# Will this change to a Trainium2 kernel pass its check?

The kernel runs 3 model parts in a row (opt350, modernb, gemma1b) on the 8 cores of one Trainium2 chip. It is written with Tile and Bass and kept as a source tree under src/, which a build step joins into one file. The check builds it, runs it in the instruction-level simulator with the race detector on, and compares the outputs with a reference. The source before the change passes.

## The change

~~~diff
--- a/src/common/exchange.py
+++ b/src/common/exchange.py
@@ -87,30 +87,6 @@
     with cx.tc.collective(replica_groups=CHIP, shared_outs=slots, sems=7, alternate_barrier_sems=True) as cc:
         yield Four(cx, cc)
     cx.in_order()
-class Pair:
-    def __init__(self, cx, cc):
-        self.cx, self.cc, self.sent = cx, cc, 0
-    def send(self, tiles, halves):
-        here, read = self.cc.sems[self.sent], self.cc.sems[-1]
-        self.sent += 1
-        self.cx.in_order()
-        for arm in self.cx.tc.SwitchCoreId(POOL, n=128):
-            pieces = halves(arm.logical % 2)
-            mask = get_dma_mask_from_physical(arm.pa.phys, arm.pa.phys ^ 1)
-            assert mask == 0xFFFF
-            for piece in pieces:
-                self.cc.remote_dma(piece, piece, remote_sem=here, pid=arm.pa.pnc ^ 1, routing_id=arm.pa.rid,
-                                   dma_engine_mask=mask, local_sem=read)
-            self.cc.wait_inc(read, 16 * len(pieces), acquire_for_writing=tiles)
-        self.cc.wait_inc(here, 16 * len(pieces), acquire=tiles)
-        self.cx.in_order()
-@contextmanager
-def pair(cx, tiles, sends):
-    with cx.tc.collective(replica_groups=CHIP, shared_outs=tiles, sems=sends + 1, alternate_barrier_sems=True) as cc:
-        yield Pair(cx, cc)
-        cx.in_order()
-        cc.wait_entry_barrier(synchronizes=tiles)
-    cx.in_order()
 def rank_on_chip(arm, rank):
     phys = logical_to_physical_core_id(arm.logical - arm.logical % 8 + rank, arm.node_id_4, trn_type="TRN2")
     return PhysicalAddress.from_phys(phys), get_dma_mask_from_physical(arm.pa.phys, phys)
--- a/src/gemma1b/layer.py
+++ b/src/gemma1b/layer.py
@@ -35,15 +35,15 @@
         g.w[name] = g.w.get(name, []) + m
 def key_weights(cx, g, m, t, sent):
     modernb_plan.load(cx, m, 3, [sent])
+    values(cx, g, 1, [t.wo_free])
 def clear(cx, g, t):
     cache.clear_values(cx, g, [t.wo_free])
 def turn_rest(cx, g):
     cache.turn_keys(cx, g, cx.dve, cx.act)
 def attention_weights(cx, g, m, t, sent):
-    cx.sp.see(sent)
+    modernb_plan.load(cx, m, 4, [sent])
     split(cx, g, [(f"w{x}", (*plan.rows(cx, f"w_{x}", getattr(g, f"w{x}")), [t.up_free, t.down_free])) for x in "vqk"],
           [("wgate", x) for x in plan.share(cx, g, "wgate", [t.down_free])])
-    values(cx, g, 1, [t.wo_free])
     values(cx, g, 0, g.keys_turned)
 def last_weights(cx, g, m, mark):
     wo, src = plan.rows(cx, "w_o", g.wo[:])
--- a/src/modernb/layer.py
+++ b/src/modernb/layer.py
@@ -30,9 +30,6 @@
 def slots(cx, m):
     with section(cx, "modernb_slots"):
         bands.clear_slots(cx, m)
-def loaded(cx, m, group):
-    with section(cx, "modernb_shared"):
-        cx.pool.see(*(m.w[name] for name in plan.SHARED[group]))
 def weights(cx, m, batch, after):
     plan.load(cx, m, batch, after)
 def keys(cx, m, y0, ready, between, meanwhile):
--- a/src/modernb/plan.py
+++ b/src/modernb/plan.py
@@ -55,25 +55,13 @@
     t.y1 = m.place("m_y1", "act", 1024, [OWN, D])
     t.y1T = m.place("m_y1T", "act", 2560, [128, KT, 16])
     t.yT = m.place("m_yT", "act", 29152, [128, KT, OWN])
-    m.expose(*t.kv, t.first, t.last, t.mine, t.y1, t.wk, t.wv, t.wq, cx.down)
+    m.expose(*t.kv, t.first, t.last, t.mine, t.y1)
     return t
-SHARED = ("wk", "wv", "wq"), ("wgate", "wup")
-BATCHES = ((), SHARED[0], SHARED[1], ("wo", "wdown"))
-def half(t, name, parity):
-    tile = getattr(t, name)
-    return tile[:, parity * KT // 2:(parity + 1) * KT // 2, :]
+BATCHES = ((), (("wk", 0, 6), ("wv", 0, 6)), (("wq", 0, 6), ("wgate", 0, 4)),
+           (("wgate", 4, 6), ("wup", 0, 6)), (("wo", 0, 6), ("wdown", 0, 9),))
 def load(cx, t, batch, after=()):
-    for name in BATCHES[batch]:
+    for name, lo, hi in BATCHES[batch]:
         src = cx.ins[f"modernb_w_{name[1:]}"][:, :].rearrange("(j p) n -> p j n", p=128)
-        if name in SHARED[0] + SHARED[1]:
-            own = lambda rank: (half(t, name, rank % 2), src[:, rank % 2 * KT // 2:(rank % 2 + 1) * KT // 2, :])
-            t.w[name] = cx.stream.load_by_rank(own, after)
-        else:
-            t.w[name] = cx.stream.load(getattr(t, name)[:, :, :], src, after)
+        t.w[name] = t.w.get(name, []) + cx.stream.load(getattr(t, name)[:, lo:hi, :], src[:, lo:hi, :], after)
         after = ()
-def own_pieces(t, group, parity):
-    return [half(t, name, parity)[:, j, at:at + 384] for name in SHARED[group] for j in range(KT // 2)
-            for at in range(0, getattr(t, name).shape[2], 384)]
-def tensors(cx, t, group):
-    return [x[:] for x in ((t.wk, t.wv, t.wq), (cx.down,))[group]]
 
--- a/src/opt350/layer.py
+++ b/src/opt350/layer.py
@@ -59,7 +59,7 @@
     with section(cx, "opt350_up_own", cx.sp, by_lanes=[t.hidT]):
         cx.pe.see(*t.x1)
         t.hid_own = hidden_own(cx, t, t.w)
-        loads(t.hid_own[-1])
+        loads(t.hid_own[3])
 def peers(cx, t, idle):
     with section(cx, "opt350_peers", by_lanes=[t.hidT]):
         idle()
--- a/src/schedule.py
+++ b/src/schedule.py
@@ -45,15 +45,10 @@
             peers.send(tokens[h], [flat(t.x1T[:, 4 * h:4 * h + 4, :])] * 3)
     opt.up_own(cx, t, lambda sent: (gemma.keys(cx, g, 0, [sent, t.east_free]), gemma.keys(cx, g, 1, [t.wo_free]),
                                     modernb.weights(cx, m, 2, [])))
-    shared = [modernb_plan.tensors(cx, m, group) for group in (0, 1)]
-    with exchange.pair(cx, shared[0] + shared[1], 2) as mate:
-        opt.peers(cx, t, lambda: gemma.clear(cx, g, t))
+    opt.peers(cx, t, lambda: gemma.clear(cx, g, t))
     peers.send(sums[0], [flat(x) for x in t.part_out[0]])
     opt.peers_rest(cx, t)
     peers.send(sums[1], [flat(x) for x in t.part_out[1]])
-    for group in (0, 1):
-        modernb.loaded(cx, m, group)
-        mate.send(shared[group], lambda parity: modernb_plan.own_pieces(m, group, parity))
     modernb.slots(cx, m)
     pieces = lambda x: [flat(x[:, 6 * h:6 * h + 6, :]) for h in (0, 1)]
     links = {-2: ([flat(m.kv[0])], [flat(m.last)]), -1: (pieces(m.kv[1]), pieces(m.mine)),
~~~

## Review

The change removes the pairwise weight exchange, and each core loads all of the modernb weights itself, in new batches. This look asks how modernb/plan.py places wk, wv, wq, wgate, wup, wo and wdown, and at which offsets.

~~~text
$ cat -n src/modernb/plan.py | sed -n '1,80p'
1	from types import SimpleNamespace
2	from src.common.arena import F32
3	from src.modernb.config import D, EDGE, FF, HALF, HT, KT, OWN, WIN
4	def place(cx):
5	    m = cx.mem
6	    t = SimpleNamespace(w={})
7	    t.wk = m.place("m_wk", "west", 0, [128, KT, D])
8	    t.wv = m.place("m_wv", "west", 9216, [128, KT, D])
9	    t.wq = m.place("m_wq", "west", 18432, [128, KT, D])
10	    view = lambda tile, lo, tiles, n: tile[:, lo:lo + tiles * n].rearrange("p (j c) -> p j c", j=tiles)
11	    cx.down = m.place("down", "down", 0, [128, 2 * KT * FF])
12	    cx.low = m.place("low", "west", 27648, [128, (KT + HT) * D])
13	    t.wo, t.wdown = view(cx.low, 0, KT, D), view(cx.low, KT * D, HT, D)
14	    t.wgate, t.wup = view(cx.down, 0, KT, FF), view(cx.down, KT * FF, KT, FF)
15	    t.mask = m.place("m_mask", "const", 7488, [128, WIN])
16	    t.maskT = m.place("m_maskT", "const", 7840, [HALF, 2, OWN])
17	    t.sel = m.place("m_sel", "const", 8032, [12, KT, HALF])
18	    t.cosT = m.place("m_cosT", "const", 9088, [128, OWN], F32)
19	    t.sinT = m.place("m_sinT", "const", 9280, [128, OWN], F32)
20	    t.rot = m.place("m_rot", "const", 9472, [128, 128])
21	    t.sign = m.place("m_sign", "const", 9728, [128, 1], F32)
22	    t.kv = [m.place(f"m_kv{i}", "act", 17408 + 1280 * i, [128, 2 * KT, (EDGE, OWN, OWN, EDGE)[i]]) for i in range(4)]
23	    t.first = m.place("m_first", "act", 15360, [128, 2 * KT, EDGE])
24	    t.last = m.place("m_last", "act", 15872, [128, 2 * KT, EDGE])
25	    t.h = m.place("m_h", "act", 0, [96, D])
26	    t.hT = m.place("m_hT", "act", 1536, [128, KT, OWN])
27	    t.kb = m.place("m_kb", "act", 2112, [128, KT, OWN])
28	    t.k1 = m.place("m_k1", "act", 2688, [128, KT, OWN], F32)
29	    t.k2 = m.place("m_k2", "act", 3840, [128, KT, OWN], F32)
30	    t.qb = m.place("m_qb", "act", 4992, [128, KT, OWN])
31	    t.q1 = m.place("m_q1", "act", 5568, [128, KT, OWN], F32)
32	    t.q2 = m.place("m_q2", "act", 6720, [128, KT, OWN], F32)
33	    t.mine = m.place("m_mine", "act", 7936, [128, 2 * KT, OWN])
34	    t.qT = m.place("m_qT", "act", 9088, [128, KT, OWN])
35	    t.win = m.place("m_win", "act", 9728, [128, 2 * KT, WIN])
36	    t.turns = m.place("m_turns", "act", 34880, [16, 2, 3, 128])
37	    t.turnrows = m.place("m_turnrows", "act", 36416, [16, 2, 96])
38	    t.v = m.place("m_v", "act", 31 * 1024, [HALF, 2, 12, 65])
39	    t.pT = m.place("m_pT", "act", 22528, [HALF, 12 * 96 + 64])
40	    t.mix = m.place("m_mix", "act", 24960, [128, KT, 64])
41	    t.mixT = m.place("m_mixT", "act", 25728, [128, KT, OWN])
42	    t.neg = m.place("m_neg", "act", 14080, [128, KT], F32)
43	    t.shift = m.place("m_shift", "act", 14112, [128, KT, 2])
44	    t.aug = m.place("m_aug", "act", 27712, [12, 2, KT, OWN])
45	    t.rsum = m.place("m_rsum", "act", 14080, [128, KT], F32)
46	    t.xT = m.place("m_xT", "act", 26752, [128, KT, OWN])
47	    t.c = m.place("m_c", "act", 25216, [128, KT, OWN], F32)
48	    t.cg = m.place("m_cg", "act", 3840, [128, KT, OWN], F32)
49	    t.vb = m.place("m_vb", "act", 2112, [128, KT, OWN])
50	    t.sqb = m.place("m_sqb", "act", 2688, [128, KT, OWN])
51	    t.wide = m.place("m_wide", "act", 27392, [128, OWN], F32)
52	    t.h2T = m.place("m_h2T", "act", 28576, [128, KT, OWN])
53	    t.gelu = m.place("m_gelu", "act", 27712, [128, HT, OWN])
54	    t.hidT = m.place("m_hidT", "act", 0, [128, HT, OWN])
55	    t.y1 = m.place("m_y1", "act", 1024, [OWN, D])
56	    t.y1T = m.place("m_y1T", "act", 2560, [128, KT, 16])
57	    t.yT = m.place("m_yT", "act", 29152, [128, KT, OWN])
58	    m.expose(*t.kv, t.first, t.last, t.mine, t.y1, t.wk, t.wv, t.wq, cx.down)
59	    return t
60	SHARED = ("wk", "wv", "wq"), ("wgate", "wup")
61	BATCHES = ((), SHARED[0], SHARED[1], ("wo", "wdown"))
62	def half(t, name, parity):
63	    tile = getattr(t, name)
64	    return tile[:, parity * KT // 2:(parity + 1) * KT // 2, :]
65	def load(cx, t, batch, after=()):
66	    for name in BATCHES[batch]:
67	        src = cx.ins[f"modernb_w_{name[1:]}"][:, :].rearrange("(j p) n -> p j n", p=128)
68	        if name in SHARED[0] + SHARED[1]:
69	            own = lambda rank: (half(t, name, rank % 2), src[:, rank % 2 * KT // 2:(rank % 2 + 1) * KT // 2, :])
70	            t.w[name] = cx.stream.load_by_rank(own, after)
71	        else:
72	            t.w[name] = cx.stream.load(getattr(t, name)[:, :, :], src, after)
73	        after = ()
74	def own_pieces(t, group, parity):
75	    return [half(t, name, parity)[:, j, at:at + 384] for name in SHARED[group] for j in range(KT // 2)
76	            for at in range(0, getattr(t, name).shape[2], 384)]
77	def tensors(cx, t, group):
78	    return [x[:] for x in ((t.wk, t.wv, t.wq), (cx.down,))[group]]
~~~

The lines place m_wk, m_wv, m_wq at 0, 9216, 18432 and low at 27648 of region west, and down at 0 of region down. This look asks in which order src/schedule.py calls the loads and what runs between them.

~~~text
$ cat -n src/schedule.py | sed -n '1,80p'
1	from src.common import exchange
2	from src.common.arena import BF, F32
3	from src.common.consts import build_consts32, place_consts
4	from src.common.core import Core
5	from src.common.rings import Side
6	from src.common.section import section
7	from src.gemma1b import layer as gemma
8	from src.gemma1b import plan as gemma_plan
9	from src.modernb import layer as modernb
10	from src.modernb import plan as modernb_plan
11	from src.opt350 import layer as opt
12	from src.opt350 import plan as opt_plan
13	def gathered(cx, name, rows, width):
14	    tile = cx.nc.dram_tensor(name, [8 * rows, width], BF)
15	    return tile, [tile[r * rows:(r + 1) * rows, :] for r in range(1, 8)]
16	def store(cx, out, own, tile, rows):
17	    cx.nc.sync.dma_start(out=out[0:rows, :], in_=own[:])
18	    cx.nc.sync.dma_start(out=out[rows:8 * rows, :], in_=tile[rows:8 * rows, :], cond=cx.sp.pid == 0, max_dma_last_dim=4096)
19	def run(tc, ins, outs):
20	    nc = tc.nc
21	    cx = Core(tc, ins, outs)
22	    cx.side = Side(cx.duos[3])
23	    cx.stat = cx.mem.place("stat", "const", 7168, [128, 64], F32)
24	    place_consts(cx)
25	    t, m, g = opt_plan.place(cx), modernb_plan.place(cx), gemma_plan.place(cx)
26	    y0_in, y0_slots = gathered(cx, "y0_in", 96, 1024)
27	    y1_in, y1_slots = gathered(cx, "y1_in", 48, 768)
28	    acc = cx.duos[3]
29	    flat = lambda x: x[:, :, :].rearrange("p a c -> p (a c)")
30	    with exchange.alltoall(cx, t.heads, lambda r: t.mixT[:, 96 * r:96 * r + 96]) as heads:
31	        with section(cx, "opt350_heads"):
32	            opt.begin(cx, t, lambda: modernb.tables(cx, m), lambda: gemma_plan.load_gain(cx, g))
33	            modernb.begin(cx, m)
34	            build_consts32(cx)
35	            gemma.begin(cx, g)
36	            opt.heads(cx, t)
37	        heads.send()
38	    tokens = [[flat(t.x1P[h][:, d, :, :]) for d in range(3)] for h in (0, 1)]
39	    sums = [[flat(x) for x in half] for half in t.part_in]
40	    with exchange.four(cx, tokens[0] + tokens[1] + sums[0] + sums[1]) as peers:
41	        modernb.constants(cx, m, lambda: opt.open_project(cx, t), lambda spare: opt.spread_gains(cx, t, spare), lambda sent: (
42	            t.w.update(cx.stream.run(opt_plan.down_loads(cx, t, 1), [sent])), modernb.weights(cx, m, 1, [])))
43	        opt.project(cx, t)
44	        for h in (0, 1):
45	            peers.send(tokens[h], [flat(t.x1T[:, 4 * h:4 * h + 4, :])] * 3)
46	    opt.up_own(cx, t, lambda sent: (gemma.keys(cx, g, 0, [sent, t.east_free]), gemma.keys(cx, g, 1, [t.wo_free]),
47	                                    modernb.weights(cx, m, 2, [])))
48	    shared = [modernb_plan.tensors(cx, m, group) for group in (0, 1)]
49	    with exchange.pair(cx, shared[0] + shared[1], 2) as mate:
50	        opt.peers(cx, t, lambda: gemma.clear(cx, g, t))
51	    peers.send(sums[0], [flat(x) for x in t.part_out[0]])
52	    opt.peers_rest(cx, t)
53	    peers.send(sums[1], [flat(x) for x in t.part_out[1]])
54	    for group in (0, 1):
55	        modernb.loaded(cx, m, group)
56	        mate.send(shared[group], lambda parity: modernb_plan.own_pieces(m, group, parity))
57	    modernb.slots(cx, m)
58	    pieces = lambda x: [flat(x[:, 6 * h:6 * h + 6, :]) for h in (0, 1)]
59	    links = {-2: ([flat(m.kv[0])], [flat(m.last)]), -1: (pieces(m.kv[1]), pieces(m.mine)),
60	             1: (pieces(m.kv[2]), pieces(m.mine)), 2: ([flat(m.kv[3])], [flat(m.first)])}
61	    with exchange.neighbours(cx, links):
62	        opt.down_own(cx, t, lambda sent: gemma.key_weights(cx, g, m, t, sent), lambda: gemma.turn_waiting(cx, g),
63	                     lambda: gemma.turn_norming(cx, g))
64	        modernb.keys(cx, m, t.y0, t.y0_marks, lambda: gemma.turn_between(cx, g), lambda: opt.rest(cx, t))
65	    with exchange.from_zero(cx, g.got[:], [g.pack[:, r, :] for r in range(8)]):
66	        with section(cx, "modernb_to_gemma1b"):
67	            modernb.queries(cx, m, lambda: gemma.turn_rest(cx, g), lambda sent: gemma.attention_weights(cx, g, m, t, sent))
68	            modernb.windows(cx, m, acc)
69	            modernb.attention(cx, m, acc)
70	            modernb.feed(cx, m, acc, lambda: gemma.small(cx, g, m))
71	            gemma.tokens(cx, g, m)
72	    modernb.out(cx, m, acc)
73	    with exchange.gather(cx, g.x2all[:].rearrange("p r j c -> p r (j c)"), g.x2[:].rearrange("p j c -> p (j c)"),
74	                         "R p c -> S p R c", [y0_slots, y1_slots]) as x2:
75	        gemma.attention(cx, g)
76	    x2.send()
77	    x2.send_rows([t.y0[:], m.y1[:]])
78	    x2.finish()
79	    quarter = [slice(288 * q, 288 * q + 288) for q in range(4)]
80	    with exchange.to_zero(cx, [[g.parts[16 * r:16 * r + 16, cut] for cut in quarter] for r in range(1, 8)],
~~~

Batches 1 and 2 load with no wait list of their own in src/schedule.py lines 42 and 47; gemma keys, issued beside batch 2, wait on sent, east_free and wo_free. This look asks which batches and waits src/gemma1b/layer.py uses.

~~~text
$ cat -n src/gemma1b/layer.py | sed -n '1,80p'
1	from concourse import mybir
2	from src.common.section import section
3	from src.common.ahead import load_table, warm
4	from src.common.arms import on_rank_zero
5	from src.common.power import Sqrt
6	from src.gemma1b import attention as att
7	from src.gemma1b import cache, plan
8	from src.gemma1b.finish import finish, residual
9	from src.gemma1b.heads import heads, new_value
10	from src.gemma1b.heads import project as project_tokens
11	from src.gemma1b.mlp import choose, down, hidden, shares
12	from src.gemma1b.project import project
13	from src.modernb import plan as modernb_plan
14	Exp = mybir.ActivationFunctionType.Exp
15	Gelu = mybir.ActivationFunctionType.Gelu_apprx_tanh
16	def begin(cx, g):
17	    g.shared = shares(cx, g)
18	def keys(cx, g, s, after):
19	    g.staged[s] = cx.stream.load(*plan.cache(cx, "k", s, g.kst[s][:]), after=after)
20	def values(cx, g, s, after=()):
21	    g.values += cx.stream.load(*plan.cache(cx, "v", s, g.v[:, s, 0:17, :]), after=after)
22	def turn_waiting(cx, g):
23	    cache.turn_keys(cx, g, cx.dve)
24	def turn_norming(cx, g):
25	    for _ in range(2):
26	        cache.turn_keys(cx, g, cx.act, cx.act)
27	    g.pending = cache.start_turn(cx, g, cx.act, cx.act)
28	def turn_between(cx, g):
29	    cache.finish_turn(cx, g, g.pending)
30	AHEAD = 6
31	LATE = 14
32	def split(cx, g, zero, others):
33	    marks = cx.stream.split([load for _, load in zero], [load for _, load in others])
34	    for (name, _), m in zip([*zero, *others], marks):
35	        g.w[name] = g.w.get(name, []) + m
36	def key_weights(cx, g, m, t, sent):
37	    modernb_plan.load(cx, m, 3, [sent])
38	def clear(cx, g, t):
39	    cache.clear_values(cx, g, [t.wo_free])
40	def turn_rest(cx, g):
41	    cache.turn_keys(cx, g, cx.dve, cx.act)
42	def attention_weights(cx, g, m, t, sent):
43	    cx.sp.see(sent)
44	    split(cx, g, [(f"w{x}", (*plan.rows(cx, f"w_{x}", getattr(g, f"w{x}")), [t.up_free, t.down_free])) for x in "vqk"],
45	          [("wgate", x) for x in plan.share(cx, g, "wgate", [t.down_free])])
46	    values(cx, g, 1, [t.wo_free])
47	    values(cx, g, 0, g.keys_turned)
48	def last_weights(cx, g, m, mark):
49	    wo, src = plan.rows(cx, "w_o", g.wo[:])
50	    share = lambda name, *args, **kw: [(name, x) for x in plan.share(cx, g, name, *args, **kw)]
51	    split(cx, g, [("wo", (wo, src, LATE * [mark])), *share("wgate", [], zero=True), *share("wup", [], zero=True),
52	                  *share("wdown", [], zero=True)],
53	          [("wo", (wo, src, [m.kv_used])), *share("wup", [m.up_free]), *share("wdown", [m.picked], 0, AHEAD)])
54	def small(cx, g, m):
55	    cx.pool.see(m.h2_mark)
56	    cache.clear_new(cx, g)
57	    cache.gains(cx, g)
58	def tokens(cx, g, m):
59	    work = lambda: heads(cx, g, m.y1T, project_tokens(cx, g, g.w, m.y1T, [m.picked]))
60	    mark, _ = on_rank_zero(cx, (cx.pe, cx.act, cx.dve), work)
61	    last_weights(cx, g, m, mark)
62	def attention(cx, g):
63	    with section(cx, "gemma1b_attention"):
64	        load_table(cx, Exp)
65	        q = g.got[:, 0:16].rearrange("p (f h c) -> p f h c", f=2, h=4)
66	        k, v = (g.got[:, at:at + 4].rearrange("p (f c) -> p f c", f=2) for at in (16, 20))
67	        x = g.got[:, 24:36].rearrange("p (j c) -> p j c", j=6)
68	        cx.dve.tick(cx.dve.eng.tensor_copy(g.x[:, 0:6, :], x))
69	        cx.dve.tick(cx.dve.eng.tensor_copy(g.x[:, 6:9, :], x[:, 0:3, :]))
70	        r, duo, full = att.scores(cx, g, q, k, g.keys_turned)
71	        value = new_value(cx, g, v, [])
72	        shifted = att.peak(cx, g, duo, full)
73	        mix = att.weigh(cx, g, r, duo, shifted, [value, *g.values], lambda: load_table(cx, Sqrt))
74	        split(cx, g, [], [("wdown", x) for x in plan.share(cx, g, "wdown", [project(cx, g, g.w, [mix])], AHEAD, 8)])
75	        choose(cx, g)
76	        warm(cx, 12, cx.ring.peek(cx.pe))
77	def feed(cx, g):
78	    with section(cx, "gemma1b_mlp"):
79	        load_table(cx, Gelu)
80	        down(cx, g, g.w, [hidden(cx, g, g.w)])
~~~

The change switches the mark handed to loads from hid_own[-1] to hid_own[3] in src/opt350/layer.py. This look asks what surrounds it in the file.

~~~text
$ cat -n src/opt350/layer.py | sed -n '1,80p'
1	from src.common.consts import FIRST_VECTORS, LATER_VECTORS, build_consts, load_vectors
2	from src.common.section import section
3	from src.common.power import Sqrt
4	from src.common.stream import FULL
5	from src.common.ahead import load_table, warm
6	from src.opt350 import plan
7	from src.opt350.attention import attention
8	from src.opt350.causal import build_masks
9	from src.opt350.ffn import add_peers, down, down_turned, hidden_own, hidden_peers, open_down, own_base
10	from src.opt350.project import first_norm, open_projection, out_projection
11	from src.opt350.second_norm import rest as norm_rest
12	from src.opt350.second_norm import second_norm, spread_rows
13	def begin(cx, t, small, later):
14	    cx.read_pids(cx.dve)
15	    t.loaded = cx.stream.run(plan.qkv_loads(cx, t))
16	    cx.stream.limit, cx.stream.size = FULL
17	    t.w = cx.stream.run(plan.small_loads(cx, t))
18	    small()
19	    cx.later_vec = load_vectors(cx, cx.sp, LATER_VECTORS)
20	    cx.stream.start_small(4)
21	    t.w["wo"] = plan.load_out(cx, t)
22	    cx.stream.start_small()
23	    later()
24	    t.w.update(cx.stream.run({**plan.up_loads(cx, t, 0, 2), **plan.down_loads(cx, t, 0)}))
25	    cx.stream.start_small()
26	    build_consts(cx)
27	    t.masks = build_masks(cx, t)
28	    t.w["xown"] = plan.load_own(cx, t)
29	    t.vec = load_vectors(cx, cx.act, FIRST_VECTORS)
30	    dve = cx.dve
31	    dve.tick(dve.eng.memset(t.shift[:], 0.0))
32	    t.ones = dve.tick(dve.eng.memset(t.v[:, :, :, 64:65], 1.0))
33	def heads(cx, t):
34	    attention(cx, t)
35	def open_project(cx, t):
36	    load_table(cx, Sqrt)
37	    t.open = cx.ring.take(cx.pe)
38	    mark = open_projection(cx, t, t.w, t.open[1])
39	    warm(cx, 5, cx.ring.peek(cx.pe))
40	    return mark
41	def spread_gains(cx, t, spare):
42	    duo = cx.ring.take(cx.pe, spare)[1]
43	    spread_rows(cx, t)
44	    warm(cx, 3, duo)
45	    out_projection(cx, t, t.w, t.open[1], 0)
46	def project(cx, t):
47	    with section(cx, "opt350_project"):
48	        r, acc = t.open
49	        marks = out_projection(cx, t, t.w, acc, 1)
50	        t.wo_free = marks[-1]
51	        warm(cx, 9, cx.side.take(cx.pe))
52	        open_down(cx, t, cx.side.duo, t.w)
53	        s, duo = cx.ring.take(cx.pe)
54	        t.x1 = first_norm(cx, t, acc, marks, duo)
55	        warm(cx, 5, cx.ring.peek(cx.pe))
56	        cx.ring.give(r, t.scaled[0], t.scaled[1])
57	        cx.ring.give(s, *t.x1)
58	def up_own(cx, t, loads):
59	    with section(cx, "opt350_up_own", cx.sp, by_lanes=[t.hidT]):
60	        cx.pe.see(*t.x1)
61	        t.hid_own = hidden_own(cx, t, t.w)
62	        loads(t.hid_own[-1])
63	def peers(cx, t, idle):
64	    with section(cx, "opt350_peers", by_lanes=[t.hidT]):
65	        idle()
66	        own_base(cx, t, cx.duos[3])
67	        t.hid_peers = hidden_peers(cx, t)
68	        t.up_free = cx.pe.last()
69	        down_turned(cx, t, t.w, 0, t.hid_peers)
70	def peers_rest(cx, t):
71	    with section(cx, "opt350_peers_rest", by_lanes=[t.hidT]):
72	        down_turned(cx, t, t.w, 1, t.hid_peers)
73	def down_own(cx, t, loads, waiting, norming):
74	    acc = cx.duos[3]
75	    with section(cx, "opt350_down_own", by_lanes=[t.hidT, t.y0], apart=[cx.act]):
76	        early, t.down_free = down(cx, t, t.w, acc, t.hid_own)
77	        loads(early)
78	        waiting()
79	        marks = add_peers(cx, t, acc)
80	        second_norm(cx, t, acc, marks)
~~~

The change hands loads the mark hid_own[3], an entry of a list that src/opt350/ffn.py builds. This look asks how long that list is, which marks it holds and which readers of up and other tiles come later.

~~~text
$ cat -n src/opt350/ffn.py | sed -n '1,80p'
1	from concourse import mybir
2	from src.common.consts import column
3	from src.opt350.config import HT, KT, OWN
4	from src.opt350.project import add_row
5	ALU = mybir.AluOpType
6	Relu = mybir.ActivationFunctionType.Relu
7	def relu(cx, t, lane, hid, cols, src):
8	    bias = column(cx, "opt350_b_up", hid)
9	    if lane is cx.act:
10	        return lane.tick(lane.eng.activation(t.hidT[:, hid, cols], src, Relu, bias=bias, scale=1.0))
11	    return lane.tick(lane.eng.tensor_scalar(t.hidT[:, hid, cols], src, bias, 0.0, op0=ALU.add, op1=ALU.max))
12	def hidden_own(cx, t, w):
13	    pe, ring = cx.pe, cx.ring
14	    r, duo = ring.take(pe)
15	    marks = []
16	    for bank, lane in ((0, cx.act), (1, cx.dve)):
17	        pe.see(w[f"wup{bank}"])
18	        outs = [(4 * bank + i, duo[:, bank * 512 + i * OWN:bank * 512 + (i + 1) * OWN]) for i in range(4)]
19	        for hid, out in outs:
20	            for j in range(KT):
21	                last = pe.eng.matmul(out, lhsT=t.wup[:, j, hid * 128:(hid + 1) * 128], rhs=t.x1T[:, j, :], start=j == 0,
22	                                     stop=j == KT - 1)
23	        lane.see(pe.tick(last))
24	        marks += [relu(cx, t, lane, hid, slice(0, OWN), out) for hid, out in outs]
25	    ring.give(r, marks[3], marks[7])
26	    return marks
27	def hidden_peers(cx, t):
28	    pe, ring = cx.pe, cx.ring
29	    marks = []
30	    for tiles in (range(0, 6), range(6, HT)):
31	        banks = []
32	        for _ in tiles[::2]:
33	            r, duo = ring.take(pe)
34	            banks += [(r, duo[:, 0:3 * OWN]), (r, duo[:, 512:512 + 3 * OWN])]
35	        for half in (0, 1):
36	            for hid, (r, out) in zip(tiles, banks):
37	                for j in range(4 * half, 4 * half + 4):
38	                    last = pe.eng.matmul(out, lhsT=t.wup[:, j, hid * 128:(hid + 1) * 128], rhs=t.x1P[half][:, :, j % 4, :],
39	                                         start=j == 0, stop=j == KT - 1)
40	                if half:
41	                    lane = (cx.act, cx.dve)[hid % 2]
42	                    lane.see(pe.tick(last))
43	                    marks.append(relu(cx, t, lane, hid, slice(OWN, 4 * OWN), out))
44	                    if hid % 2:
45	                        ring.give(r, *marks[-2:])
46	    return marks
47	def down(cx, t, w, acc, ready):
48	    pe = cx.pe
49	    for n in (0, 1):
50	        cut = slice(n * 512, (n + 1) * 512)
51	        for m in range(HT):
52	            if n == 0:
53	                pe.see(ready[m], w[f"wdown{m // 4}"])
54	            last = pe.eng.matmul(acc[0:OWN, cut], lhsT=t.hidT[:, m, 0:OWN], rhs=t.wdown[:, m, cut], start=False, stop=False)
55	            if n == 0 and m == 2:
56	                early = pe.tick(last)
57	    return early, pe.tick(last)
58	def down_turned(cx, t, w, h, ready):
59	    pe, act, dve, ring = cx.pe, cx.act, cx.dve, cx.ring
60	    for g in (0, 2):
61	        r, duo = ring.take(pe)
62	        ends = []
63	        for bank, lane in ((0, act), (1, dve)):
64	            c = 4 * h + g + bank
65	            out = duo[:, bank * 512:bank * 512 + 3 * OWN]
66	            for m in range(HT):
67	                pe.see(ready[m], w[f"wdown{m // 4}"])
68	                last = pe.eng.matmul(out, lhsT=t.wdown[:, m, c * 128:(c + 1) * 128], rhs=t.hidT[:, m, OWN:4 * OWN],
69	                                     start=m == 0, stop=m == HT - 1)
70	            lane.see(pe.tick(last))
71	            copy = lane.eng.copy if lane is act else lane.eng.tensor_copy
72	            for d in range(3):
73	                mark = lane.tick(copy(t.part_out[h][d][:, g + bank, :], out[:, d * OWN:(d + 1) * OWN]))
74	            ends.append(mark)
75	        ring.give(r, *ends)
76	def open_down(cx, t, acc, w):
77	    add_row(cx, t, acc, 1, [w["rows1"]])
78	def own_base(cx, t, acc):
79	    pe = cx.pe
80	    for n in (0, 1):
~~~

The hid_own list has eight marks, four on ACT and four on DVE, so hid_own[3] is an ACT mark and hid_own[-1] a DVE mark. This look asks which lines of src/ outside act and const place a tile in down, west, mid, east, eastmid or up.

~~~text
$ grep -rnE '"(west|down|east|eastmid|up|mid)"|alloc_sbuf|cx\.(low|down|up)\b' src
src/opt350/plan.py:8:    t.x = m.place("o_x", "east", 0, [128, BLK, D])
src/opt350/plan.py:9:    t.xT = m.place("o_xT", "east", 12 * K, [128, KT, TOK])
src/opt350/plan.py:10:    t.wq = m.place("o_wq", "east", 24 * K, [128, KT, 128])
src/opt350/plan.py:11:    t.wk = m.place("o_wk", "east", 26 * K, [128, KT, 128])
src/opt350/plan.py:12:    t.wv = m.place("o_wv", "east", 28 * K, [128, KT, 128])
src/opt350/plan.py:13:    t.wo = m.place("o_wo", "mid", 0, [128, KT, D])
src/opt350/plan.py:14:    cx.up = m.place("up", "up", 0, [128, 16 * K])
src/opt350/plan.py:15:    t.wup = cx.up[:, 0:8 * K].rearrange("p (j c) -> p j c", j=KT)
src/opt350/plan.py:16:    t.wdown = cx.up[:, 8 * K:16 * K].rearrange("p (j c) -> p j c", j=HT)
src/opt350/plan.py:31:    t.gmrow = m.place("o_gmrow", "west", 27 * K, [65, D])
src/opt350/plan.py:33:    t.xown = m.place("o_xown", "west", 29 * K, [OWN, D])
src/opt350/plan.py:39:    t.y0 = m.place("o_y0", "eastmid", 44544, [OWN, D])
src/gemma1b/plan.py:8:    t.kT = m.place("g_kT", "east", 0, [128, OWN, 2, BLK, 128])
src/gemma1b/plan.py:9:    t.kst = [m.place(f"g_kst{s}", "eastmid", 17408 + 8704 * s, [128, BLK, E]) for s in range(OWN)]
src/gemma1b/plan.py:10:    t.v = m.place("g_v", "eastmid", 26112, [128, OWN, BLK + 1, E])
src/gemma1b/plan.py:12:    t.wgate, t.wup = mlp(cx.up), mlp(cx.down)
src/gemma1b/plan.py:13:    t.wdown = cx.low[0:HALF, 0:8 * D].rearrange("p (a n) -> p a n", a=8)
src/gemma1b/plan.py:14:    view = lambda lo, n: cx.up[:, lo:lo + KT * n].rearrange("p (j c) -> p j c", j=KT)
src/gemma1b/plan.py:16:    t.wo = m.place("g_wo", "west", 0, [128, 8, D])
src/gemma1b/plan.py:17:    t.mine = m.place("g_mine", "west", 50688, [HALF, 2, 4, 32])
src/gemma1b/plan.py:18:    t.x2all = m.place("g_x2all", "west", 51456, [128, 8, KT, OWN], F32)
src/gemma1b/plan.py:19:    t.got = m.place("g_got", "west", 52224, [128, 36])
src/gemma1b/plan.py:20:    t.some = m.place("g_some", "west", 51200, [128, 8], F32)
src/gemma1b/plan.py:21:    t.other = m.place("g_other", "west", 51232, [128, 1], F32)
src/modernb/plan.py:7:    t.wk = m.place("m_wk", "west", 0, [128, KT, D])
src/modernb/plan.py:8:    t.wv = m.place("m_wv", "west", 9216, [128, KT, D])
src/modernb/plan.py:9:    t.wq = m.place("m_wq", "west", 18432, [128, KT, D])
src/modernb/plan.py:11:    cx.down = m.place("down", "down", 0, [128, 2 * KT * FF])
src/modernb/plan.py:12:    cx.low = m.place("low", "west", 27648, [128, (KT + HT) * D])
src/modernb/plan.py:13:    t.wo, t.wdown = view(cx.low, 0, KT, D), view(cx.low, KT * D, HT, D)
src/modernb/plan.py:14:    t.wgate, t.wup = view(cx.down, 0, KT, FF), view(cx.down, KT * FF, KT, FF)
src/modernb/plan.py:58:    m.expose(*t.kv, t.first, t.last, t.mine, t.y1, t.wk, t.wv, t.wq, cx.down)
src/modernb/plan.py:78:    return [x[:] for x in ((t.wk, t.wv, t.wq), (cx.down,))[group]]
src/common/arena.py:9:    "east": (BASE + 10 * K, 30 * K),
src/common/arena.py:10:    "mid": (BASE + 40 * K, 16 * K),
src/common/arena.py:11:    "eastmid": (BASE + 10 * K, 46 * K),
src/common/arena.py:12:    "up": (BASE + 56 * K, 32 * K),
src/common/arena.py:13:    "down": (BASE + 88 * K, 27 * K),
src/common/arena.py:14:    "west": (BASE + 115 * K, 56 * K),
src/common/arena.py:28:        t = self.nc.alloc_sbuf_tensor_at(name, list(shape), dtype, offset=first + at)
~~~

The modernb weight marks are held in m.w, and readers may take them by name in other files. This look asks which lines of src/modernb see or read wk, wv, wq, wgate, wup, wo and wdown.

~~~text
$ grep -rnE 'w(k|v|q|gate|up|o|down)\b|\bw\[' src/modernb
src/modernb/layer.py:35:        cx.pool.see(*(m.w[name] for name in plan.SHARED[group]))
src/modernb/mlp.py:16:        for b, name in ((0, "wgate"), (1, "wup")):
src/modernb/mlp.py:17:            pe.see(w[name])
src/modernb/mlp.py:32:            pe.see(w["wdown"], ready[m // 5])
src/modernb/mlp.py:34:            last = pe.eng.matmul(acc[:, c * OWN:(c + 1) * OWN], lhsT=t.wdown[:, m, c * 128:(c + 1) * 128],
src/modernb/project.py:12:        pe.see(w["wo"], mark)
src/modernb/project.py:15:                last = pe.eng.matmul(acc[:, i * OWN:(i + 1) * OWN], lhsT=t.wo[:, j, i * 128:(i + 1) * 128], rhs=t.mixT[:, j],
src/modernb/plan.py:7:    t.wk = m.place("m_wk", "west", 0, [128, KT, D])
src/modernb/plan.py:8:    t.wv = m.place("m_wv", "west", 9216, [128, KT, D])
src/modernb/plan.py:9:    t.wq = m.place("m_wq", "west", 18432, [128, KT, D])
src/modernb/plan.py:13:    t.wo, t.wdown = view(cx.low, 0, KT, D), view(cx.low, KT * D, HT, D)
src/modernb/plan.py:14:    t.wgate, t.wup = view(cx.down, 0, KT, FF), view(cx.down, KT * FF, KT, FF)
src/modernb/plan.py:58:    m.expose(*t.kv, t.first, t.last, t.mine, t.y1, t.wk, t.wv, t.wq, cx.down)
src/modernb/plan.py:60:SHARED = ("wk", "wv", "wq"), ("wgate", "wup")
src/modernb/plan.py:61:BATCHES = ((), SHARED[0], SHARED[1], ("wo", "wdown"))
src/modernb/plan.py:70:            t.w[name] = cx.stream.load_by_rank(own, after)
src/modernb/plan.py:72:            t.w[name] = cx.stream.load(getattr(t, name)[:, :, :], src, after)
src/modernb/plan.py:78:    return [x[:] for x in ((t.wk, t.wv, t.wq), (cx.down,))[group]]
src/modernb/scores.py:45:    dve.see(pe.tick(pe.eng.transpose(bank, t.shift[:].rearrange("p j two -> p (j two)"), cx.ident[:])))
src/modernb/qkv.py:25:    k = project(cx, t.wk, t.hT, duo[:, 0:N], [w["wk"], *ready])
src/modernb/qkv.py:27:    pe.see(w["wv"])
src/modernb/qkv.py:28:    standing(cx, duo2, t.wv, t.hT, 4, OWN)
src/modernb/qkv.py:30:    used = standing(cx, duo2[:, 4 * OWN:], t.wv, t.hT, 2, OWN, first=4)
src/modernb/qkv.py:44:    q = project(cx, t.wq, t.hT, duo[:, 0:N], [w["wq"]])
~~~

The readers take their marks through see, and cx comes from src/common/core.py. This look asks where see, tick and last come from.

~~~text
$ cat -n src/common/core.py | sed -n '1,80p'
1	from src.common.arena import Arena
2	from src.common.lanes import Lane
3	from src.common.rings import DuoRing
4	from src.common.stream import Stream
5	class Core:
6	    def __init__(self, tc, ins, outs):
7	        nc = tc.nc
8	        self.tc, self.nc, self.ins, self.outs = tc, nc, ins, outs
9	        self.pe = Lane(tc, nc.tensor, "pe")
10	        self.act = Lane(tc, nc.scalar, "act")
11	        self.dve = Lane(tc, nc.vector, "dve")
12	        self.pool = Lane(tc, nc.gpsimd, "pool")
13	        self.sp = Lane(tc, nc.sync, "sp")
14	        self.lanes = (self.pe, self.act, self.dve, self.pool, self.sp)
15	        self.fin = tc.alloc_semaphore("fin")
16	        self.mem = Arena(nc)
17	        self.duos = self.mem.duos
18	        self.stream = Stream(tc, self.sp)
19	        self.ring = DuoRing(self.duos[:3])
20	        self.marks, self.tables = {}, 0
21	        self.vec_sem = [tc.alloc_semaphore("vec_sp"), tc.alloc_semaphore("vec_act")]
22	        self.own_sem = tc.alloc_semaphore("own")
23	        self.gain_sem = tc.alloc_semaphore("gain")
24	        self.turn_sem = tc.alloc_semaphore("turn")
25	    def in_order(self):
26	        self.tc.no_sync_barrier()
27	    def read_pids(self, *lanes):
28	        for lane in lanes:
29	            lane.pid = lane.eng.partition_id()
~~~

The lanes are Lane objects from src/common/lanes.py. This look asks whether Lane.see flattens mark lists.

~~~text
$ grep -rnE . src/common/lanes.py
1:class Lane:
2:    def __init__(self, tc, engine, name):
3:        self.eng = engine
4:        self.sem = tc.alloc_semaphore(name)
5:        self.n = 0
6:        self.seen = {}
7:    def tick(self, inst):
8:        inst.then_inc(self.sem, 1)
9:        self.n += 1
10:        return (self.sem, self.n)
11:    def last(self):
12:        return (self.sem, self.n)
13:    def see(self, *marks):
14:        for mark in marks:
15:            if isinstance(mark, list):
16:                self.see(*mark)
17:                continue
18:            sem, count = mark
19:            if count > self.seen.get(sem.num, 0):
20:                self.eng.wait_ge(sem, count)
21:                self.seen[sem.num] = count
22:    def do(self, inst):
23:        mark = self.tick(inst)
24:        self.see(mark)
25:        return mark
~~~

Lane.see flattens lists. Values 1 now loads in key_weights, earlier than before, while clear_values touches the same cache. This look asks which bytes of g.v src/gemma1b/cache.py clears and when, and what staged keys wait for.

~~~text
$ cat -n src/gemma1b/cache.py | sed -n '1,80p'
1	from concourse import mybir
2	from src.common.consts import OUT, ROW, columns
3	from src.common.rings import as_bf16
4	from src.gemma1b.config import BLK, OWN
5	ALU = mybir.AluOpType
6	X = mybir.AxisListType.X
7	TURNS = [(s, f, b) for s in range(OWN) for f in (0, 1) for b in range(BLK)]
8	def start_turn(cx, t, *lanes):
9	    pe, ring = cx.pe, cx.ring
10	    r, duo = ring.take(pe)
11	    banks = []
12	    for half, lane in enumerate(lanes):
13	        lo = t.turned_keys
14	        blocks = TURNS[lo:lo + 8]
15	        t.turned_keys += len(blocks)
16	        bank = as_bf16(duo)[:, half * 1024:half * 1024 + 128 * len(blocks)]
17	        for i, (s, f, b) in enumerate(blocks):
18	            pe.see(t.staged[s])
19	            last = pe.eng.transpose(bank[:, i * 128:(i + 1) * 128], t.kst[s][:, b, f * 128:(f + 1) * 128], cx.ident[:])
20	        banks.append((lane, bank, lo * 128, len(blocks) * 128, pe.tick(last)))
21	    return r, banks
22	def finish_turn(cx, t, started):
23	    out = t.kT[:].rearrange("p s f b c -> p (s f b c)")
24	    r, banks = started
25	    ends = []
26	    for lane, bank, at, n, full in banks:
27	        lane.see(full)
28	        cut = out[:, at:at + n]
29	        ends.append(lane.tick(lane.eng.copy(cut, bank) if lane is cx.act else lane.eng.tensor_copy(cut, bank)))
30	    cx.ring.give(r, *ends)
31	    t.keys_turned += ends
32	def turn_keys(cx, t, *lanes):
33	    finish_turn(cx, t, start_turn(cx, t, *lanes))
34	def clear_new(cx, t):
35	    pool = cx.pool
36	    t.cleared = pool.do(pool.eng.memset(t.sum8[:], 0.0))
37	    for tile in (t.xg, t.part4, t.high, t.low, t.parts):
38	        pool.do(pool.eng.memset(tile[:], 0.0))
39	    pool.do(pool.eng.memset(t.tail[:, 1:128], OUT))
40	    pool.do(pool.eng.memset(t.tail[:, 0:1], 0.0))
41	def clear_values(cx, t, ready):
42	    pool = cx.pool
43	    pool.see(*ready)
44	    for s in range(OWN):
45	        pool.do(pool.eng.memset(t.v[:, s, BLK, :], 0.0))
46	def gains(cx, t):
47	    dve = cx.dve
48	    dve.see(t.gain_in)
49	    dve.tick(dve.eng.tensor_scalar_add(t.gain4[:], t.gain4[:], 1.0))
50	    dve.see(t.cleared)
51	    with cx.nc.allow_low_precision(reason="a single one and zeros"):
52	        dve.tick(dve.eng.tensor_reduce(t.sum8[:, 0:16], cx.ident[:].rearrange("p (r c) -> p c r", c=16), X, ALU.add))
53	    dve.tick(dve.eng.tensor_reduce(t.sum4[:], cx.ident32[:].rearrange("p (b q) -> p q b", q=32), X, ALU.add))
54	    at = ROW["gemma1b_g_a"][0]
55	    dve.tick(dve.eng.tensor_scalar_add(t.gain[:].rearrange("p n j -> p (n j)"), cx.vcols[:, at:at + 36], 1.0))
56	    for h in range(5):
57	        dve.tick(dve.eng.tensor_copy(t.gqk[:, h, :], columns(cx, "gemma1b_g_qn" if h < 4 else "gemma1b_g_kn")))
~~~

clear_values touches just block 17 of g.v, which values loads skip. wk, wv, wq are read in src/modernb/qkv.py. This look asks whether every reader there sees its weight marks.

~~~text
$ cat -n src/modernb/qkv.py | sed -n '1,60p'
1	from concourse import mybir
2	from src.common.matmul import standing
3	from src.modernb.config import EDGE, KT, OWN
4	ALU = mybir.AluOpType
5	N = KT * OWN
6	def project(cx, w, hT, bank, ready):
7	    cx.pe.see(*ready)
8	    return standing(cx, bank, w, hT, KT, OWN)
9	def turn_by_position(cx, t, out, raw, a, b, bank, rot_bank, full, ready):
10	    pe, act, dve = cx.pe, cx.act, cx.dve
11	    act.see(full)
12	    rounded = act.tick(act.eng.copy(raw[:].rearrange("p j c -> p (j c)"), bank))
13	    pe.see(rounded)
14	    swapped = pe.tick(pe.eng.matmul(rot_bank, lhsT=t.rot[:], rhs=raw[:].rearrange("p j c -> p (j c)"), start=True, stop=True))
15	    wide = lambda table: table[:].unsqueeze(1).to_broadcast([128, KT, OWN])
16	    shape = lambda x: x.rearrange("p (j c) -> p j c", j=KT)
17	    dve.see(rounded, *ready)
18	    dve.tick(dve.eng.tensor_tensor(a[:], shape(bank), wide(t.cosT), ALU.mult))
19	    dve.see(swapped)
20	    both = dve.do(dve.eng.tensor_tensor(b[:], shape(rot_bank), wide(t.sinT), ALU.mult))
21	    return both, dve.tick(dve.eng.tensor_tensor(out, a[:], b[:], ALU.add))
22	def keys_values(cx, t, w, ready, tables):
23	    ring, pe, act = cx.ring, cx.pe, cx.act
24	    r, duo = ring.take(pe)
25	    k = project(cx, t.wk, t.hT, duo[:, 0:N], [w["wk"], *ready])
26	    s, duo2 = ring.take(pe)
27	    pe.see(w["wv"])
28	    standing(cx, duo2, t.wv, t.hT, 4, OWN)
29	    read, turned = turn_by_position(cx, t, t.mine[:, 0:KT, :], t.kb, t.k1, t.k2, duo[:, 0:N], duo[:, 512:512 + N], k, tables)
30	    used = standing(cx, duo2[:, 4 * OWN:], t.wv, t.hT, 2, OWN, first=4)
31	    act.see(used)
32	    copied = act.tick(act.eng.copy(t.mine[:, KT:2 * KT, :], duo2[:, 0:N].rearrange("p (j c) -> p j c", j=KT)))
33	    ring.give(r, read)
34	    ring.give(s, copied)
35	    for lane, mark, tiles in ((cx.dve, turned, slice(0, KT)), (act, copied, slice(KT, 2 * KT))):
36	        lane.see(mark)
37	        copy = lane.eng.copy if lane is act else lane.eng.tensor_copy
38	        lane.tick(copy(t.first[:, tiles, :], t.mine[:, tiles, 0:EDGE]))
39	        lane.tick(copy(t.last[:, tiles, :], t.mine[:, tiles, OWN - EDGE:OWN]))
40	    return used
41	def queries(cx, t, w):
42	    ring, pe = cx.ring, cx.pe
43	    r, duo = ring.take(pe)
44	    q = project(cx, t.wq, t.hT, duo[:, 0:N], [w["wq"]])
45	    read, turned = turn_by_position(cx, t, t.qT[:], t.qb, t.q1, t.q2, duo[:, 0:N], duo[:, 512:512 + N], q, [])
46	    ring.give(r, read)
47	    t.q_used = q
48	    return turned
~~~

The tiles o_xown and o_gmrow lie in west bytes that low covers from 27648 on. This look asks which lines read them, where q_used is used, and which sizes HT, KT, D, FF, BLK and E have.

~~~text
$ grep -rnE 'xown|gmrow|q_used|^(HT|KT|D|FF|BLK|E|OWN|HID|KT, ?D|.*(BLK|FF|HT)).* = [^m]*$|BATCHES|\.wo\[|xT\[|\.xT\b' src
src/opt350/mix.py:32:    return act.tick(act.eng.activation(t.mixT[:, cut], bank, Identity, bias=column(cx, "opt350_b_v"), scale=1.0))
src/opt350/config.py:1:D, TOK, HEADS, E, FF = 1024, 768, 16, 64, 4096
src/opt350/config.py:3:OWN = TOK // CORES
src/opt350/config.py:4:KT = D // 128
src/opt350/config.py:5:BLK = TOK // 128
src/opt350/config.py:6:HID = FF // 4
src/opt350/config.py:7:HT = HID // 128
src/opt350/config.py:8:EPS = 1e-5
src/opt350/layer.py:28:    t.w["xown"] = plan.load_own(cx, t)
src/opt350/project.py:16:    pe.see(w["xown"])
src/opt350/project.py:19:        last = pe.eng.matmul(acc[0:OWN, cut], lhsT=cx.ident[0:OWN, 0:OWN], rhs=t.xown[:, cut], start=False, stop=False)
src/opt350/project.py:29:            last = pe.eng.matmul(acc[0:OWN, cut], lhsT=t.heads[far][:, s % 4, :], rhs=t.wo[:, s, cut], start=False, stop=s == KT - 1)
src/opt350/plan.py:9:    t.xT = m.place("o_xT", "east", 12 * K, [128, KT, TOK])
src/opt350/plan.py:31:    t.gmrow = m.place("o_gmrow", "west", 27 * K, [65, D])
src/opt350/plan.py:33:    t.xown = m.place("o_xown", "west", 29 * K, [OWN, D])
src/opt350/plan.py:57:        "gm0": (t.gmrow[0:1, :], row("g_m")), "gm1": (t.gmrow[64:65, :], row("b_m")),
src/opt350/plan.py:62:    cx.pool.eng.dma_start(out=t.xown[:], in_=src).then_inc(cx.own_sem, 16)
src/opt350/plan.py:68:        marks += cx.stream.load_by_rank(lambda rank: (t.wo[:, 4 * i:4 * i + 4, :], half(rank, i)))
src/opt350/second_norm.py:11:            last = pe.eng.matmul(duo[0:OWN, cut], lhsT=cx.ones[row, 0:OWN], rhs=t.gmrow[row, cut], start=True, stop=True)
src/opt350/qkv.py:18:        cut = t.xT[:, :, b * 128:(b + 1) * 128]
src/opt350/qkv.py:31:                                 rhs=t.xT[:, j, tokens], start=j == 0, stop=j == KT - 1)
src/opt350/qkv.py:45:            last = pe.eng.matmul(duo[:, b * 128:(b + 1) * 128], lhsT=t.xT[:, j, at:at + 128], rhs=t.wv[:, j, :],
src/gemma1b/config.py:1:D, TOK, HEADS, E, PAST, FF = 1152, 16, 4, 256, 2176, 6912
src/gemma1b/config.py:3:OWN = TOK // CORES
src/gemma1b/config.py:4:KT = D // 128
src/gemma1b/config.py:5:BLK = PAST // 128
src/gemma1b/config.py:6:HID = 928
src/gemma1b/config.py:8:HID4 = HID // 4
src/gemma1b/config.py:11:EPS = 1e-6
src/gemma1b/layer.py:49:    wo, src = plan.rows(cx, "w_o", g.wo[:])
src/gemma1b/attention.py:61:        out = t.mixT[:].rearrange("p (h f) s -> p f s h", f=2)[:, f, :, :]
src/modernb/mix.py:31:        marks.append(act.tick(act.eng.copy(t.mixT[:, tiles, :].rearrange("p j q -> p (j q)"), bank[:, 0:3 * OWN])))
src/modernb/config.py:1:D, TOK, HEADS, E, FF = 768, 384, 12, 64, 1152
src/modernb/config.py:3:OWN = TOK // CORES
src/modernb/config.py:4:KT = D // 128
src/modernb/config.py:5:HT = FF // 128
src/modernb/config.py:7:EDGE = REACH - OWN
src/modernb/config.py:10:EPS = 1e-5
src/modernb/layer.py:49:    loads(m.q_used)
src/modernb/project.py:8:    pe.eng.matmul(acc[:, 0:N], lhsT=cx.ident[:], rhs=t.xT[:].rearrange("p j c -> p (j c)"), start=True, stop=False)
(48 lines in all)
~~~

Does the changed kernel pass the build, race detector and comparison?

## Verdict

1. The change removes the pair exchange; each core loads whole weights, wo and wdown load after q_used, values 1 load in key_weights, and the loads of up_own wait for hid_own[3].
2. Weights: wgate marks of batches 2 and 3 are concatenated; Lane.see flattens lists, and qkv.py lines 25, 27, 44, mlp.py lines 17, 32 and project.py line 12 wait for them. The tile ranges 0:4, 4:6 and 0:9 cover KT=6 and HT=9.
3. hid_own[3] is ACT instead of DVE. kst[0] (eastmid 17408 to 26112) overlaps o_xT and o_wq and keeps east_free; kst[1] keeps wo_free.
4. Values 1: g_v lies at 26112, one s is 18*256*2 = 9216 bytes, so s=1 starts at 35328, past kst[1] (ends 34816). It overlaps o_wo, guarded by wo_free; clear_values touches block 17, which the load skips.
5. low overlaps o_gmrow and o_xown; SP sees early, then q_used, both later PE marks than those PE reads.
6. The main risk, values 1, is closed, so the kernel likely passes.

Forecast: passes.

## The check

~~~text
tile_stack_opt350_modernb_gemma1b.py: 51 modules, 2452 lines
Relative error of output 0 in the simulator: 3.932e-03
Relative error of output 1 in the simulator: 6.167e-03
Relative error of output 2 in the simulator: 8.863e-03
1 passed
~~~

## What the pass rests on

The changed kernel passes the check, with relative errors of 3.932e-03, 6.167e-03 and 8.863e-03. The exchange used to have Pool see the m_wq loads; now the PE wait in src/modernb/qkv.py line 44 is the explicit wait read for them. Does the check fail when that wait is taken away?

In the changed kernel each core fills m_wq by its own SP loads, and the wait on w["wq"] in src/modernb/qkv.py line 44 orders these DMA writes before the matmuls of queries. The Pool wait in loaded and the receives of Pair are gone, and m_wq is now private, so its section releases it at entry and Tile likely adds no wait. The staged keys that PE sees were issued before the wq loads, so they cover nothing. Without the wait the race detector should report a RaceCondition between a load of m_wq and a PE read.

~~~diff
--- a/src/modernb/qkv.py
+++ b/src/modernb/qkv.py
@@ -41,7 +41,7 @@
 def queries(cx, t, w):
     ring, pe = cx.ring, cx.pe
     r, duo = ring.take(pe)
-    q = project(cx, t.wq, t.hT, duo[:, 0:N], [w["wq"]])
+    q = project(cx, t.wq, t.hT, duo[:, 0:N], [])
     read, turned = turn_by_position(cx, t, t.qT[:], t.qb, t.q1, t.q2, duo[:, 0:N], duo[:, 512:512 + N], q, [])
     ring.give(r, read)
     t.q_used = q
~~~

The build should succeed, and the run should stop with a data race (RaceCondition) on m_wq between the DMA writes from the SP queue and the PE matmul reads of queries.

~~~text
tile_stack_opt350_modernb_gemma1b.py: 51 modules, 2452 lines
E   concourse.bass_interp.WorkerRaceCondition: Worker process crashed during simulation: 1 (exit code 1), 2 (exit code 1), 3 (exit code 1), 4 (exit code 1), 5 (exit code 1), 6 (exit code 1), 7 (exit code 1), 8 (exit code 1)
E   Worker 1 raised bass_rust.RaceCondition: Single-core race (core 0)
E   READ(timed_kernel/m_wq_154) without proper synchronization with prior op WRITE(timed_kernel/m_wq_154) that updates stream_all12 to 64, but this READ only waited on stream_all12 >= 48. The prior op is SDMA packets on HWDGE queue of SP (qSPDynamicHW) engines 0,1,2,3,4,5,6,7,8,9,10,11,12,13,14,15 (#76 on engine 0).
E   Prior Instruction I-9583 :  SP DMACopy wait:S[stream_all4]>=64 out=[dt.bfloat16@timed_kernel/m_wq_154_set+2304:[[4608, 128], [1, 768]]] in=[dt.bfloat16@modernb_w_q_set+294912:[[768, 128], [1, 768]]] queue=qSPDynamicHW mode=Copy oob_is_err=True cce_op=AluOpType.bypass single_packet=False ant_dge_precooked=True  update:S[stream_all12]+=16 layer=timed_kernel
E   Current Instruction I-14830 :  PE Matmult out=[dt.float32@duo0_set:[[1024, 128], [1, 48]]] in=[dt.bfloat16@timed_kernel/m_hT_171_set+144:[[288, 128], [1, 48]], dt.bfloat16@timed_kernel/m_wq_154_set+2304:[[4608, 128], [1, 128]]] start_tensor_calc=False stop_tensor_calc=False tile_size=(128, 128) tile_position=(0, 0)  layer=timed_kernel
E   Prior WRITE AP: PhysicalAccessPattern(ap=[[4608, 128], [1, 768]], offset=2304, dtype=dt.bfloat16, dynamic_ap_info=None, memref='timed_kernel/m_wq_154', memsetref='timed_kernel/m_wq_154_set', shape_register=None, bass_ap=None)
E   Current READ AP: PhysicalAccessPattern(ap=[[4608, 128], [1, 128]], offset=2304, dtype=dt.bfloat16, dynamic_ap_info=None, memref='timed_kernel/m_wq_154', memsetref='timed_kernel/m_wq_154_set', shape_register=None, bass_ap=None)
E   Shadow view of prior WRITE:803
E   Shadow view of current READ:1194
E   Prior Instruction Traceback:
E     File "test_sim_stack_opt350_modernb_gemma1b.py", line 1161, in test_tile_stack_opt350_modernb_gemma1b
E       _rtest()
E     File "test_sim_stack_opt350_modernb_gemma1b.py", line 867, in test_tile_stack_opt350_modernb_gemma1b
E       _ret = tile_stack_opt350_modernb_gemma1b_kernel(tc, ins, outs)
E     File "src/main.py:8, in tile_stack_opt350_modernb_gemma1b_kernel
E       schedule__run(tc, ins, outs)
E     File "src/schedule.py:46, in schedule__run
E       opt350_layer__up_own(cx, t, lambda sent: (gemma1b_layer__keys(cx, g, 0, [sent, t.east_free]), gemma1b_layer__keys(cx, g, 1, [t.wo_free]),
E     File "src/opt350/layer.py:62, in opt350_layer__up_own
E       loads(t.hid_own[3])
E     File "src/schedule.py:47, in <lambda>
E       modernb_layer__weights(cx, m, 2, [])))
E     File "src/modernb/layer.py:34, in modernb_layer__weights
E       modernb_plan__load(cx, m, batch, after)
E     File "src/modernb/plan.py:65, in modernb_plan__load
E       t.w[name] = t.w.get(name, []) + cx.stream.load(getattr(t, name)[:, lo:hi, :], src[:, lo:hi, :], after)
E     File "src/common/stream.py:51, in load
E       self.start(piece, pair, self.flying)
E     File "src/common/stream.py:44, in start
E       self.lane.eng.dma_start(out=dst, in_=src, max_dma_last_dim=common_stream__RUN).then_inc(*mark[:1], 16)
E   Current Instruction Traceback:
E     File "test_sim_stack_opt350_modernb_gemma1b.py", line 1161, in test_tile_stack_opt350_modernb_gemma1b
E       _rtest()
E     File "test_sim_stack_opt350_modernb_gemma1b.py", line 867, in test_tile_stack_opt350_modernb_gemma1b
E       _ret = tile_stack_opt350_modernb_gemma1b_kernel(tc, ins, outs)
E     File "src/main.py:8, in tile_stack_opt350_modernb_gemma1b_kernel
E       schedule__run(tc, ins, outs)
E     File "src/schedule.py:62, in schedule__run
E       modernb_layer__queries(cx, m, lambda: gemma1b_layer__turn_rest(cx, g), lambda sent: gemma1b_layer__attention_weights(cx, g, m, t, sent))
E     File "src/modernb/layer.py:45, in modernb_layer__queries
...
E     File "src/common/matmul.py:7, in common_matmul__standing
E       last = pe.eng.matmul(out[:, i * n:(i + 1) * n], lhsT=w[:, j, at:at + 128], rhs=x[:, j], start=j == 0,
E   caused by RuntimeError: in instruction I-14830: OpDebugInfo(OpDebugInfoData { op_name: None, tensorizer_id: None, filename: Some("tile_stack_opt350_modernb_gemma1b.py"), lineno: Some(749), bass_funcname: Some("common_matmul__standing"), kernel_name: Some("test_tile_stack_opt350_modernb_gemma1b:timed_kernel"), 
E   (The other workers' errors are in this exception's `raised`, and on stderr.)
1 failed
~~~

## Why

In the changed kernel each core loads all of m_wq through the SP queue, and plan.load keeps the marks in t.w. In src/modernb/qkv.py, line 44 hands w["wq"] to project, where PE sees those marks before its matmuls. With that list emptied, the race detector reported a RaceCondition on core 0: the load raises stream_all12 to 64, while the PE read had only waited for 48. The changed kernel with the wait passed. These two runs isolate the m_wq wait; they do not isolate wo_free for the earlier values load, the switch to hid_own[3] or the joined wgate marks.

Line 44 kept PE's wait on the m_wq load marks both before the change and in the version that passed, and without it the changed kernel raced.

Read before the verdict: src/modernb/plan.py:1-80, src/schedule.py:1-80, src/gemma1b/layer.py:1-80, src/opt350/layer.py:1-80, src/opt350/ffn.py:1-80, src/common/core.py:1-80, src/gemma1b/cache.py:1-80, src/modernb/qkv.py:1-60.
